# Will this change to a Trainium2 kernel pass its check?

The kernel runs 3 model parts in a row (lintf, moonenc, read2) on the 8 cores of one Trainium2 chip. It is written with Tile and Bass and kept as a source tree under src/, which a build step joins into one file. The check builds it, runs it in the instruction-level simulator with the race detector on, and compares the outputs with a reference. The source before the change passes.

## The change

~~~diff
--- a/src/read2/plan.py
+++ b/src/read2/plan.py
@@ -48,7 +48,7 @@
         self.wide = z.put("wide", [OWN, 8, OWN], BF)
         self.mixer = z.put("mixer", [P, OWN], BF)
         self.fin = z.put("fin", [OWN, D], BF)
-NAMES = ("pe", "ac", "dv", "po", "fp", "fd", "fa", "sc", "mx", "ex", "tn", "ev", "va", "acc", "peC", "acC", "dvC", "sent")
+NAMES = ("pe", "ac", "dv", "po", "fp", "fd", "fa", "sc", "mx", "ex", "tn", "ev", "va", "tot", "acc", "peC", "acC", "dvC", "sent")
 LANDS = ("h1", "pt0", "pt1", "h2", "st", "pk0", "pk1", "fin", "y0", "y1")
 class Marks:
     def __init__(self, tc):
--- a/src/read2/readout.py
+++ b/src/read2/readout.py
@@ -55,37 +55,41 @@
     if g >= 2:
         act.wait_ge(T.va, g - 1)
     act.activation(R.pT[:, g % 2].rearrange("p v t -> p (v t)"), out, AF.Copy).then_inc(T.ev, 1)
+def sums(K, g):
+    dve, R, T = K.dve, K.r, K.rm
+    total = R.stat[:, 1:2]
+    dve.wait_ge(T.ex, 1 if g == 0 else 2 * g + 1)
+    if g == 0:
+        dve.tensor_copy(total, R.gs[:, 0:1]).then_inc(T.tot, 1)
+        return
+    dve.wait_ge(T.tot, g)
+    dve.scalar_tensor_tensor(total, total, R.al[:, g : g + 1], R.gs[:, g : g + 1], OP.mult, OP.add).then_inc(T.tot, 1)
+    if g == C.GROUPS - 1:
+        dve.tensor_copy(R.stat[:, 0:1], R.nm[:, g : g + 1]).then_inc(T.tot, 1)
 def values(K, g):
     pe, dve, R, T = K.pe, K.dve, K.r, K.rm
-    total, final = R.stat[:, 1:2], g == C.GROUPS - 1
+    final, alpha = g == C.GROUPS - 1, R.al[:, g : g + 1]
     out = K.pairs[0 if final else 3][:, :, : C.HALF]
     pe.wait_ge(T.ev, g + 1)
     if g and not final:
-        pe.wait_ge(T.acc, 2 * g)
+        pe.wait_ge(T.acc, g)
     for n in range(2):
         pairs = [(R.pT[:, g % 2, v, :], R.tab[:, g * C.TILES + v, n * C.HALF : (n + 1) * C.HALF]) for v in range(C.TILES)]
         last = mm.chain(pe, out[:, n, :], pairs)
         if n or final:
             last.then_inc(T.va, 1)
-    if g == 0:
-        dve.wait_ge(T.ex, 1)
-        dve.tensor_copy(total, R.gs[:, 0:1]).then_inc(T.acc, 1)
-        dve.wait_ge(T.va, 1)
-        dve.tensor_copy(R.o[:], out).then_inc(T.acc, 1)
-        return
-    alpha = R.al[:, g : g + 1]
-    dve.wait_ge(T.ex, 2 * g + 1)
-    dve.wait_ge(T.acc, 2 * g)
-    dve.scalar_tensor_tensor(total, total, alpha, R.gs[:, g : g + 1], OP.mult, OP.add).then_inc(T.acc, 1)
+    dve.wait_ge(T.acc, g)
     if final:
-        dve.tensor_copy(R.stat[:, 0:1], R.nm[:, g : g + 1]).then_inc(T.acc, 1)
         pack = R.pack[:].rearrange("p (n c) -> p n c", n=2)
         for n in range(2):
             dve.wait_ge(T.va, g + 1 + n)
             dve.scalar_tensor_tensor(pack[:, n], R.o[:, n], alpha, out[:, n], OP.mult, OP.add).then_inc(T.acc, 1)
         return
     dve.wait_ge(T.va, g + 1)
-    dve.scalar_tensor_tensor(R.o[:], R.o[:], alpha, out, OP.mult, OP.add).then_inc(T.acc, 1)
+    if g == 0:
+        dve.tensor_copy(R.o[:], out).then_inc(T.acc, 1)
+    else:
+        dve.scalar_tensor_tensor(R.o[:], R.o[:], alpha, out, OP.mult, OP.add).then_inc(T.acc, 1)
 def run(K):
     rows(K)
     for g in range(2):
@@ -93,6 +97,7 @@
         running_max(K, g)
     weights(K, 0)
     turned(K, 0)
+    sums(K, 0)
     for g in range(C.GROUPS):
         if g + 2 < C.GROUPS:
             scores(K, g + 2)
@@ -100,15 +105,16 @@
         if g + 1 < C.GROUPS:
             weights(K, g + 1)
             turned(K, g + 1)
+            sums(K, g + 1)
         values(K, g)
     send(K)
 def send(K):
     pool, R, T = K.pool, K.r, K.rm
-    pool.wait_ge(T.acc, 2 * C.GROUPS)
+    pool.wait_ge(T.tot, C.GROUPS + 1)
     exchange.scatter(pool, R.stA[:], R.stat[:], T.land_st, T.sent, "R (S r) c -> S r R c", r=C.OWN)
     for n in range(2):
         at = slice(n * C.HALF, (n + 1) * C.HALF)
-        pool.wait_ge(T.acc, 2 * C.GROUPS + 1 + n)
+        pool.wait_ge(T.acc, C.GROUPS + n)
         mark = T.land_pk1 if n else T.land_pk0
         exchange.scatter(pool, R.pkA[:, at], R.pack[:, at], mark, T.sent, "R (S r) c -> S (R r) c", r=C.OWN)
 
~~~

## Review

The diff moves the running total out of values into a new function sums on its own semaphore tot, and lowers the counts on acc. This look opens src/read2/readout.py, the file of the second hunk. Which engine writes R.gs, R.al and R.nm, and behind which waits?

~~~text
$ cat -n src/read2/readout.py | sed -n '1,62p'
1	from src.common import banks, exchange, mm, softmax
2	from src.common.names import AF, OP, P
3	from src.read2 import config as C
4	def rows(K):
5	    pe, act, dve, R, T = K.pe, K.act, K.dve, K.r, K.rm
6	    pe.wait_ge(T.land_h2, 16)
7	    a, b = (banks.half(K.pairs, n) for n in (2, 3))
8	    x = R.h2A
9	    mm.turn(pe, K.c.ident, [(a[:, n * P : (n + 1) * P], x[:, n * P : (n + 1) * P]) for n in range(2)]).then_inc(T.pe, 1)
10	    last = [(b[64 * n : 64 * n + 64, 256:384], x[:, 512:]) for n in range(2)]
11	    mm.turn(pe, K.c.ident, [(b[:, n * P : (n + 1) * P], x[:, (n + 2) * P : (n + 3) * P]) for n in range(2)] + last).then_inc(T.pe, 1)
12	    dve.wait_ge(T.pe, 9)
13	    dve.tensor_copy(R.h2T[:, 0:2, :].rearrange("p b t -> p (b t)"), a[:, :256]).then_inc(T.dv, 1)
14	    act.wait_ge(T.pe, 10)
15	    act.activation(R.h2T[:, 2:5, :].rearrange("p b t -> p (b t)"), b[:, :384], AF.Copy).then_inc(T.ac, 1)
16	def scores(K, g):
17	    pe, R, T = K.pe, K.r, K.rm
18	    if g >= 2:
19	        pe.wait_ge(T.ex, 1 if g == 2 else 2 * (g - 2))
20	    out = [K.pairs[g % 2][:, n, :] for n in range(2)]
21	    for n in range(2):
22	        for b in range(4):
23	            if g == n == 0 and b % 2 == 0:
24	                pe.wait_ge(T.dv if b == 0 else T.ac, 16 if b == 0 else 4)
25	            mm.chain(pe, out[n], [(R.h2T[:, b, :], R.tabT[:, C.SLOT[g], b, n * 512 : (n + 1) * 512])], start=b == 0, stop=False)
26	    for n in range(2):
27	        half = slice(64 * n, 64 * n + 64)
28	        last = mm.chain(pe, out[n], [(R.h2T[half, 4, :], R.tab4[half, g, :])], start=False)
29	    last.then_inc(T.sc, 1)
30	def running_max(K, g):
31	    dve, R, T = K.dve, K.r, K.rm
32	    dve.wait_ge(T.sc, g + 1)
33	    out = R.nm if g == 0 else R.raw
34	    softmax.minus_max(dve, out[:, g : g + 1], K.pairs[g % 2][:]).then_inc(T.mx, 1)
35	    if g:
36	        dve.wait_ge(T.mx, 2 * g)
37	        dve.tensor_tensor(R.nm[:, g : g + 1], R.raw[:, g : g + 1], R.nm[:, g - 1 : g], OP.min).then_inc(T.mx, 1)
38	def weights(K, g):
39	    act, R, T = K.act, K.r, K.rm
40	    act.wait_ge(T.mx, 2 * g + 1)
41	    if g >= 2:
42	        act.wait_ge(T.tn, g - 1)
43	    pr = R.pr[:, g % 2, :].rearrange("p (n k) -> p n k", n=2)
44	    softmax.exps(act, pr, K.pairs[g % 2][:], R.nm[:, g : g + 1], R.gs[:, g : g + 1]).then_inc(T.ex, 1)
45	    if g:
46	        act.activation(R.al[:, g : g + 1], R.nm[:, g - 1 : g], AF.Exp, scale=-1.0, bias=R.nm[:, g : g + 1]).then_inc(T.ex, 1)
47	def turned(K, g):
48	    pe, act, R, T = K.pe, K.act, K.r, K.rm
49	    pe.wait_ge(T.ex, 1 if g == 0 else 2 * g)
50	    if g >= 2:
51	        pe.wait_ge(T.ev, g - 1)
52	    out = banks.half(K.pairs, 4 + g % 2)
53	    mm.turn(pe, K.c.ident, [(out[:, v * P : (v + 1) * P], R.pr[:, g % 2, v * P : (v + 1) * P]) for v in range(C.TILES)]).then_inc(T.tn, 1)
54	    act.wait_ge(T.tn, g + 1)
55	    if g >= 2:
56	        act.wait_ge(T.va, g - 1)
57	    act.activation(R.pT[:, g % 2].rearrange("p v t -> p (v t)"), out, AF.Copy).then_inc(T.ev, 1)
58	def values(K, g):
59	    pe, dve, R, T = K.pe, K.dve, K.r, K.rm
60	    total, final = R.stat[:, 1:2], g == C.GROUPS - 1
61	    out = K.pairs[0 if final else 3][:, :, : C.HALF]
62	    pe.wait_ge(T.ev, g + 1)
~~~

ACT writes R.gs and R.al under ex (lines 44 and 46) behind mx; R.nm comes from running_max on DVE under mx, its g=0 column through softmax.minus_max at line 34. Hazards so far: DVE would wait acc at count 0 for g=0, a new semaphore enters NAMES, R.stat is written and scattered earlier, possibly over live bytes. How does src/read2/plan.py, from the diff, place stat and stA and build the marks?

~~~text
$ cat -n src/read2/plan.py | sed -n '1,75p'
1	from src.common.arena import ZONES, Zone
2	from src.common.names import BF, F32, P
3	from src.read2.config import D, GROUPS, HID, KB, KP, OWN, TILES
4	class Plan:
5	    READOUT = ("stA", "pkA", "finA", "h2T", "pr", "pT", "o", "pack", "raw", "nm", "al", "gs", "stat", "cf", "cs", "small", "wide", "mixer", "fin")
6	    def __init__(self, nc, y):
7	        z = Zone(nc, "read", "r")
8	        self.gu = z.put("gu", [KP, KB, 2 * HID], BF)
9	        self.wd = z.put("wd", [KP, 2, D], BF)
10	        self.gain = z.put("gain", [OWN, 2, D], BF)
11	        self.h1A = z.put("h1A", [P, D], BF)
12	        self.ptA = z.put("ptA", [P, D], BF)
13	        self.h2A = z.put("h2A", [P, D], BF)
14	        self.stA = z.put("stA", [OWN, 8, 2], F32)
15	        self.tab = Zone(nc, "table", "r").put("tab", [P, GROUPS * TILES, D], BF)
16	        span = sum(ZONES[n][1] for n in ("mlp", "qkv", "x", "norm"))
17	        self.tabT = Zone(nc, "mlp", "r", span=span).put("tabT", [P, GROUPS, 4, 1024], BF)
18	        z = Zone(nc, "wo", "r")
19	        self.tab4 = z.put("tab4", [P, GROUPS, 512], BF)
20	        self.pkA = z.put("pkA", [P, D], BF)
21	        self.finA = z.put("finA", [P, D], BF)
22	        self.y = y[:OWN]
23	        z = Zone(nc, "turnw", "r")
24	        self.h1 = z.put("h1", [OWN, D], BF)
25	        self.hT = z.put("hT", [KP, KB, P], BF)
26	        self.th = z.put("th", [P, HID], F32)
27	        self.hid = z.put("hid", [P, HID], BF)
28	        self.hidT = z.put("hidT", [KP, 2, P], BF)
29	        self.part = z.put("part", [P, D], BF)
30	        self.h2 = z.put("h2", [OWN, D], BF)
31	        self.h2T = z.put("h2T", [P, 5, P], BF)
32	        self.pr = z.put("pr", [P, 2, 1024], BF)
33	        self.pT = z.put("pT", [P, 2, TILES, P], BF)
34	        self.o = z.put("o", [P, 2, D // 2], F32)
35	        self.pack = z.put("pack", [P, D], BF)
36	        self.st = z.put("st", [OWN, 2, 6], F32)
37	        self.mv = z.put("mv", [OWN, 2], F32)
38	        self.ms = z.put("ms", [OWN, 1], F32)
39	        self.rstd = z.put("rstd", [OWN, 1], F32)
40	        self.raw = z.put("raw", [P, 8], F32)
41	        self.nm = z.put("nm", [P, 8], F32)
42	        self.al = z.put("al", [P, 8], F32)
43	        self.gs = z.put("gs", [P, 8], F32)
44	        self.stat = z.put("stat", [P, 2], F32)
45	        self.cf = z.put("cf", [OWN, 8], F32)
46	        self.cs = z.put("cs", [OWN, 8], F32)
47	        self.small = z.put("small", [OWN, 8], F32)
48	        self.wide = z.put("wide", [OWN, 8, OWN], BF)
49	        self.mixer = z.put("mixer", [P, OWN], BF)
50	        self.fin = z.put("fin", [OWN, D], BF)
51	NAMES = ("pe", "ac", "dv", "po", "fp", "fd", "fa", "sc", "mx", "ex", "tn", "ev", "va", "acc", "peC", "acC", "dvC", "sent")
52	LANDS = ("h1", "pt0", "pt1", "h2", "st", "pk0", "pk1", "fin", "y0", "y1")
53	class Marks:
54	    def __init__(self, tc):
55	        for n in NAMES:
56	            setattr(self, n, tc.alloc_semaphore("r_" + n))
57	        for n in LANDS:
58	            setattr(self, "land_" + n, tc.alloc_semaphore("r_land_" + n, fresh=True))
~~~

Plan puts stA in zone read after h2A, and stat in zone turnw after gs; Marks at lines 54-58 calls tc.alloc_semaphore per name, with fresh=True for the landing marks alone. The seat of each mark after va therefore may shift by one. Where in src/ is alloc_semaphore defined, who else calls it, and who frees or clears?

~~~text
$ grep -rnE 'alloc_semaphore|fresh|free_semaphore|sem_clear|clear_sem|semaphore|Marks\(' src
src/schedule.py:24:    K.made, K.vec, K.end, K.end2, K.gone, K.gone2 = (tc.alloc_semaphore(n) for n in ("made", "vec", "end", "end2", "gone", "gone2"))
src/schedule.py:25:    K.l, K.lm = LintfPlan(nc), LintfMarks(tc)
src/schedule.py:26:    K.m, K.mm = MoonencPlan(nc, K.l.y), MoonencMarks(tc)
src/schedule.py:27:    K.r, K.rm = Read2Plan(nc, K.m.y), Read2Marks(tc)
src/common/stream.py:3:    return [tc.alloc_semaphore(f"load{k}") for k in range(RING)]
src/common/stream.py:7:            marks, semaphore, count = name
src/common/stream.py:8:            queue.wait_ge(getattr(getattr(K, marks), semaphore), count)
src/moonenc/plan.py:39:            setattr(self, n, tc.alloc_semaphore("m_" + n))
src/moonenc/plan.py:40:        self.land_qkv = [tc.alloc_semaphore(f"m_land_qkv{l}", fresh=True) for l in range(2)]
src/moonenc/plan.py:42:        self.land_v = [tc.alloc_semaphore(f"m_land_v{l}", fresh=True) for l in range(2)]
src/moonenc/plan.py:43:        self.land_mix = [tc.alloc_semaphore(f"m_land_mix{l}", fresh=True) for l in range(2)]
src/moonenc/plan.py:45:        self.out_qkv0, self.out_qkv1, self.out_mix0, self.out_mix1 = (tc.alloc_semaphore(f"m_out{n}") for n in range(4))
src/read2/plan.py:56:            setattr(self, n, tc.alloc_semaphore("r_" + n))
src/read2/plan.py:58:            setattr(self, "land_" + n, tc.alloc_semaphore("r_land_" + n, fresh=True))
src/lintf/plan.py:48:            setattr(self, n, tc.alloc_semaphore("l_" + n, fresh=n == "ready"))
src/lintf/plan.py:50:            setattr(self, "land_" + n, tc.alloc_semaphore("l_land_" + n, fresh=True))
~~~

The callers are six marks at src/schedule.py:24, the three plan files and src/common/stream.py:3; no clear by those names was shown, and the definition of alloc_semaphore lies outside src/. This look opens src/schedule.py, named by that grep. In what order do the phases run, and does anything name the semaphores of read2?

~~~text
$ cat -n src/schedule.py | sed -n '12,91p'
12	from src.moonenc.plan import Marks as MoonencMarks
13	from src.moonenc.plan import Plan as MoonencPlan
14	from src.read2 import fill
15	from src.read2 import loads as read2_loads
16	from src.read2 import program as read2
17	from src.read2.config import FILL
18	from src.read2.plan import Marks as Read2Marks
19	from src.read2.plan import Plan as Read2Plan
20	def setup(tc, ins):
21	    nc = tc.nc
22	    K = SimpleNamespace(tc=tc, nc=nc, pe=nc.tensor, act=nc.scalar, dve=nc.vector, pool=nc.gpsimd, sp=nc.sync)
23	    K.pairs, K.ring, K.c = banks.place(nc), stream.ring(tc), Consts(nc)
24	    K.made, K.vec, K.end, K.end2, K.gone, K.gone2 = (tc.alloc_semaphore(n) for n in ("made", "vec", "end", "end2", "gone", "gone2"))
25	    K.l, K.lm = LintfPlan(nc), LintfMarks(tc)
26	    K.m, K.mm = MoonencPlan(nc, K.l.y), MoonencMarks(tc)
27	    K.r, K.rm = Read2Plan(nc, K.m.y), Read2Marks(tc)
28	    K.ins = {n: {k[len(n) + 1 :]: v for k, v in ins.items() if k.startswith(n + "_")} for n in ("lintf", "moonenc", "read2")}
29	    return K
30	def weights(K):
31	    loads = lintf_loads.loads(K.l, K.c, K.ins["lintf"]) | moonenc_loads.loads(K.m, K.c, K.ins["moonenc"]) | read2_loads.loads(K.r, K.ins["read2"])
32	    stream.run(K.act, K, order.EARLY, order.N, loads)
33	    stream.run(K.sp, K, order.FIRST, order.N, loads)
34	    pid = K.sp.partition_id()
35	    loads |= lintf_loads.own(K.l, K.ins["lintf"], pid) | moonenc_loads.own(K.c, K.ins["moonenc"], pid)
36	    stream.run(K.sp, K, order.OWN + order.REST, order.N, loads)
37	def spread_results(K, y0, y1):
38	    K.pool.wait_ge(K.rm.land_h2, 16)
39	    exchange.gather(K.pool, y0[:, :, :], K.l.y[:], K.rm.land_y0, K.rm.sent, "R p f -> S R p f")
40	    exchange.gather(K.pool, y1[:, :, :], K.m.y[:], K.rm.land_y1, K.rm.sent, "R p f -> S R p f")
41	    K.sp.wait_ge(K.rm.land_y0, 16)
42	    K.sp.wait_ge(K.rm.land_y1, 16)
43	    K.sp.sem_inc(K.gone, 1)
44	def placed(K):
45	    own = [getattr(K.r, n) for n in K.r.READOUT]
46	    found = []
47	    for plan in (K.c, K.l, K.m, K.r):
48	        for v in vars(plan).values():
49	            found += v if isinstance(v, list) else list(v.values()) if isinstance(v, dict) else [v]
50	    found = [t for t in found if hasattr(t, "alloc_name") and all(t is not o for o in own)]
51	    both = [K.c.ident, K.r.h2A, K.r.tab, K.r.tabT, K.r.tab4, *K.pairs]
52	    results = [K.l.y, K.m.y]
53	    layers = [t[:] for t in found + K.pairs if all(t is not y for y in results)]
54	    return layers, [t[:] for t in results], [t[:] for t in own + both if t is not K.r.finA]
55	def run(tc, ins, outs):
56	    K = setup(tc, ins)
57	    nc = tc.nc
58	    y = [nc.dram_tensor(f"y{n}_all", [8, 96, width], BF) for n, width in ((0, 1024), (1, 416))]
59	    layers, results, readout_only = placed(K)
60	    with tc.tile_critical(name="layers", done={(K.end, 1): layers, (K.gone, 1): [t[:, :, :] for t in y] + results}):
61	        K.act.preload_act_table(AF.Exp)
62	        weights(K)
63	        lintf.run(K)
64	        moonenc.run(K)
65	        read2.enter(K)
66	        fill.wait_all(K, K.pool, len(FILL))
67	        K.pool.sem_inc(K.end, 1)
68	        spread_results(K, *y)
69	    for n in range(2):
70	        nc.sync.dma_start(outs[n].rearrange("(i s r) c -> s i r c", s=8, r=16), y[n][:, :, :].rearrange("s (i r) c -> s i r c", r=16))
71	    tc.no_sync_barrier()
72	    with tc.tile_critical(name="readout", done={(K.end2, 1): readout_only, (K.gone2, 1): [K.r.finA[:]]}):
73	        read2.leave(K)
74	        K.sp.wait_ge(K.rm.land_fin, 16)
75	        K.sp.sem_inc(K.gone2, 1)
76	        for n, sends in (("qkv0", 2), ("qkv1", 2), ("mix0", 1), ("mix1", 1)):
77	            K.pool.wait_ge(getattr(K.mm, "out_" + n), 16 * sends)
78	        K.pool.wait_ge(K.rm.sent, 16 * 10)
79	        K.pool.sem_inc(K.end2, 1)
80	    nc.sync.dma_start(outs[2][:, :], K.r.finA[:])
~~~

Lines 55-79 of src/schedule.py show two critical sections, layers then readout; the end waits name sent at 160 and not acc or tot. Line 27 shows the marks of read2 allocated last of the three plans. Hazard: one more allocation may exceed a pool or reuse a seat. Where does lib/concourse define alloc_semaphore, its fresh argument and wait_ge?

~~~text
$ grep -rnE 'def (alloc_semaphore|wait_ge|tile_critical|_alloc_sem\w*|free_semaphore\w*)\b|fresh\b.*(bool|=)|[Oo]ut of semaphores|NUM_SEM\w*' lib/concourse
(library or docs, not printed)
~~~

The grep pointed to tile_rust.pyi lines 734-751, bass_primitives_rust.pyi line 206 and bass_core_rust.pyi line 1551. This look reads the first. Does a plain allocation draw on the same ids as one with fresh=True, so that one more mark before the landing marks of read2 could leave none, and how is exhaustion reported?

~~~text
$ cat -n lib/concourse/tile_rust.pyi | sed -n '728,755p'
(library or docs, not printed)
~~~

The stub gives a plain mark an id preferably freed by an earlier kernel of the same context and a fresh one an id outside the poison set; it states no size, so those lines do not settle exhaustion. From the diff: who else in src/ waits or increments acc, tot or land_st, touches stat or stA, fixes GROUPS, calls readout.run, or already waits at a count of 0?

~~~text
$ grep -rnE '\.acc\b|\.tot\b|land_st\b|\.stat\b|\.stA\b|GROUPS|readout\.|wait_ge\([^,]+, (0|g|l|n|k|i|2 \* [a-z])\)|wait_ge\([^,]+, [0-9]+ \* [a-z]\)' src
src/read2/config.py:3:GROUPS, TILES = 6, 8
src/read2/readout.py:36:        dve.wait_ge(T.mx, 2 * g)
src/read2/readout.py:60:    total, final = R.stat[:, 1:2], g == C.GROUPS - 1
src/read2/readout.py:64:        pe.wait_ge(T.acc, 2 * g)
src/read2/readout.py:72:        dve.tensor_copy(total, R.gs[:, 0:1]).then_inc(T.acc, 1)
src/read2/readout.py:74:        dve.tensor_copy(R.o[:], out).then_inc(T.acc, 1)
src/read2/readout.py:78:    dve.wait_ge(T.acc, 2 * g)
src/read2/readout.py:79:    dve.scalar_tensor_tensor(total, total, alpha, R.gs[:, g : g + 1], OP.mult, OP.add).then_inc(T.acc, 1)
src/read2/readout.py:81:        dve.tensor_copy(R.stat[:, 0:1], R.nm[:, g : g + 1]).then_inc(T.acc, 1)
src/read2/readout.py:85:            dve.scalar_tensor_tensor(pack[:, n], R.o[:, n], alpha, out[:, n], OP.mult, OP.add).then_inc(T.acc, 1)
src/read2/readout.py:88:    dve.scalar_tensor_tensor(R.o[:], R.o[:], alpha, out, OP.mult, OP.add).then_inc(T.acc, 1)
src/read2/readout.py:96:    for g in range(C.GROUPS):
src/read2/readout.py:97:        if g + 2 < C.GROUPS:
src/read2/readout.py:100:        if g + 1 < C.GROUPS:
src/read2/readout.py:107:    pool.wait_ge(T.acc, 2 * C.GROUPS)
src/read2/readout.py:108:    exchange.scatter(pool, R.stA[:], R.stat[:], T.land_st, T.sent, "R (S r) c -> S r R c", r=C.OWN)
src/read2/readout.py:111:        pool.wait_ge(T.acc, 2 * C.GROUPS + 1 + n)
src/read2/plan.py:3:from src.read2.config import D, GROUPS, HID, KB, KP, OWN, TILES
src/read2/plan.py:14:        self.stA = z.put("stA", [OWN, 8, 2], F32)
src/read2/plan.py:15:        self.tab = Zone(nc, "table", "r").put("tab", [P, GROUPS * TILES, D], BF)
src/read2/plan.py:17:        self.tabT = Zone(nc, "mlp", "r", span=span).put("tabT", [P, GROUPS, 4, 1024], BF)
src/read2/plan.py:19:        self.tab4 = z.put("tab4", [P, GROUPS, 512], BF)
src/read2/plan.py:44:        self.stat = z.put("stat", [P, 2], F32)
src/read2/loads.py:13:    for g in range(C.GROUPS):
src/read2/program.py:25:    readout.run(K)
src/read2/combine.py:6:    minus, sums = R.stA[:, :, 0], R.stA[:, :, 1]
src/read2/combine.py:8:    dve.wait_ge(T.land_st, 16)
~~~

GROUPS is 6, the acc users printed lie in readout.py, and src/read2/combine.py line 8 waits land_st 16 then uses stA. No wait at a literal 0 was printed, though the changed DVE wait on acc has 0 for g=0. Do the primitives stub and related library files say that a wait value must be positive, or state the pool's size?

~~~text
$ grep -rnE 'wait.{0,40}(>= ?1\b|> ?0\b|positive|non-?zero|of 0\b|value 0|<= ?0|zero)|(value|wait_value) (<=|<|==) ?[01]\b|semaphores? (pool|budget|ids|count)|[0-9]+ semaphores|free_semaphores|_semaphores_?(left|max)|reserved_sem' lib/concourse
(library or docs, not printed)
~~~

Those matches named no rule against a wait at 0 and no pool size; bacc.py lines 48 and 130 onward treat a shortage of ids. This look reads the wait_ge stub at bass_primitives_rust.pyi line 206, found by the earlier library grep. Does the stub accept a value of 0, or state any bound on the value?

~~~text
$ cat -n lib/concourse/bass_primitives_rust.pyi | sed -n '196,232p'
(library or docs, not printed)
~~~

From the diff, the rest of src/read2/readout.py decides the order of the engines. Does DVE meet running_max(g+2) before the new sums(g+1), and what stands first on Pool in send?

~~~text
$ cat -n src/read2/readout.py | sed -n '58,114p'
58	def values(K, g):
59	    pe, dve, R, T = K.pe, K.dve, K.r, K.rm
60	    total, final = R.stat[:, 1:2], g == C.GROUPS - 1
61	    out = K.pairs[0 if final else 3][:, :, : C.HALF]
62	    pe.wait_ge(T.ev, g + 1)
63	    if g and not final:
64	        pe.wait_ge(T.acc, 2 * g)
65	    for n in range(2):
66	        pairs = [(R.pT[:, g % 2, v, :], R.tab[:, g * C.TILES + v, n * C.HALF : (n + 1) * C.HALF]) for v in range(C.TILES)]
67	        last = mm.chain(pe, out[:, n, :], pairs)
68	        if n or final:
69	            last.then_inc(T.va, 1)
70	    if g == 0:
71	        dve.wait_ge(T.ex, 1)
72	        dve.tensor_copy(total, R.gs[:, 0:1]).then_inc(T.acc, 1)
73	        dve.wait_ge(T.va, 1)
74	        dve.tensor_copy(R.o[:], out).then_inc(T.acc, 1)
75	        return
76	    alpha = R.al[:, g : g + 1]
77	    dve.wait_ge(T.ex, 2 * g + 1)
78	    dve.wait_ge(T.acc, 2 * g)
79	    dve.scalar_tensor_tensor(total, total, alpha, R.gs[:, g : g + 1], OP.mult, OP.add).then_inc(T.acc, 1)
80	    if final:
81	        dve.tensor_copy(R.stat[:, 0:1], R.nm[:, g : g + 1]).then_inc(T.acc, 1)
82	        pack = R.pack[:].rearrange("p (n c) -> p n c", n=2)
83	        for n in range(2):
84	            dve.wait_ge(T.va, g + 1 + n)
85	            dve.scalar_tensor_tensor(pack[:, n], R.o[:, n], alpha, out[:, n], OP.mult, OP.add).then_inc(T.acc, 1)
86	        return
87	    dve.wait_ge(T.va, g + 1)
88	    dve.scalar_tensor_tensor(R.o[:], R.o[:], alpha, out, OP.mult, OP.add).then_inc(T.acc, 1)
89	def run(K):
90	    rows(K)
91	    for g in range(2):
92	        scores(K, g)
93	        running_max(K, g)
94	    weights(K, 0)
95	    turned(K, 0)
96	    for g in range(C.GROUPS):
97	        if g + 2 < C.GROUPS:
98	            scores(K, g + 2)
99	            running_max(K, g + 2)
100	        if g + 1 < C.GROUPS:
101	            weights(K, g + 1)
102	            turned(K, g + 1)
103	        values(K, g)
104	    send(K)
105	def send(K):
106	    pool, R, T = K.pool, K.r, K.rm
107	    pool.wait_ge(T.acc, 2 * C.GROUPS)
108	    exchange.scatter(pool, R.stA[:], R.stat[:], T.land_st, T.sent, "R (S r) c -> S r R c", r=C.OWN)
109	    for n in range(2):
110	        at = slice(n * C.HALF, (n + 1) * C.HALF)
111	        pool.wait_ge(T.acc, 2 * C.GROUPS + 1 + n)
112	        mark = T.land_pk1 if n else T.land_pk0
113	        exchange.scatter(pool, R.pkA[:, at], R.pack[:, at], mark, T.sent, "R (S r) c -> S (R r) c", r=C.OWN)
~~~

The stub states no bound on the value, so a wait at 0 stays open. Lines 99-103 put running_max(g+2) before the place of sums(g+1) on DVE, and lines 105-108 show the stat scatter first in send. Does lib/concourse use a wait at 0, or give a number for the semaphore pool?

~~~text
$ grep -rnE 'wait_ge\([^()]+, 0\)|(NUM|MAX)_SEM[A-Z]*|num_semaphores|max_semaphores|semaphores.{0,20}\b256\b|\b256\b.{0,20}semaphores|wait_value.{0,12}(> 0|>= 1|== 0|< 1)' lib/concourse
(library or docs, not printed)
~~~

Those lines showed no wait at 0 and gave budgets of custom communication kernels (80 in bii_rdh_invariant.py, 68 in ring_config.py), not the whole pool. This look lists the mark names in src/, from the allocating lines printed before, with variable wait counts. Does the kernel take many ids already, and does any existing wait reach a count of 0?

~~~text
$ grep -rnE '^(NAMES|LANDS|[A-Z]+) = \(?"|^RING|for n in \("|for n in NAMES|for [a-z]+ in .*: *$.*land|wait_ge\([^,]+, [^)]*\b(l|k|n|i|base|at|count|layer)\b[^)]*\)' src
src/main.py:2:EIGHT = ("core_a", "core_b", "hbm")
src/schedule.py:24:    K.made, K.vec, K.end, K.end2, K.gone, K.gone2 = (tc.alloc_semaphore(n) for n in ("made", "vec", "end", "end2", "gone", "gone2"))
src/schedule.py:28:    K.ins = {n: {k[len(n) + 1 :]: v for k, v in ins.items() if k.startswith(n + "_")} for n in ("lintf", "moonenc", "read2")}
src/schedule.py:77:            K.pool.wait_ge(getattr(K.mm, "out_" + n), 16 * sends)
src/common/stream.py:1:RING = 16
src/common/stream.py:12:            queue.wait_ge(K.ring[n % RING], 16 * (n // RING))
src/order.py:1:EARLY = ("l.g_a", "l.b_a", "l.g_m", "l.b_m")
src/order.py:7:OWN = ("l.xo", "m.cos", "m.sin")
src/moonenc/mlp.py:9:    K.pe.wait_ge(K.ring[n % RING], 16 * (n // RING + 1))
src/moonenc/mlp.py:20:        engine.wait_ge(T.peC, pe0 + n + 1)
src/moonenc/mlp.py:28:    pe.wait_ge(T.acC, l * C.AC_C + 1)
src/moonenc/mlp.py:54:        act.wait_ge(T.peC, l * C.PE_C + 6 + g)
src/moonenc/mlp.py:68:        pe.wait_ge(T.acC, l * C.AC_C + 4 + g)
src/moonenc/mlp.py:72:    dve.wait_ge(T.peC, l * C.PE_C + 9)
src/moonenc/project.py:9:    for n in ("cos", "sin"):
src/moonenc/project.py:10:        pool.wait_ge(K.ring[N["m." + n] % RING], 16 * (N["m." + n] // RING + 1))
src/moonenc/project.py:29:        act.wait_ge(T.peA, pe0 + 3 + n)
src/moonenc/project.py:45:        dve.wait_ge(T.dvA, dv0 + 8 + 2 * n)
src/moonenc/plan.py:35:NAMES = ("peA", "acA", "dvA", "poA", "peB", "acB", "dvB", "sc", "mx", "ex", "tn", "evd", "eva", "va", "peC", "acC", "dvC", "poC", "vec")
src/moonenc/plan.py:38:        for n in NAMES:
src/moonenc/normed.py:27:        engine.wait_ge(pe, pe0 + n + 1)
src/moonenc/attend.py:23:        pe.wait_ge(T.dvB, l * C.DV_B + 2 + i)
src/moonenc/attend.py:24:        pe.wait_ge(T.acB, l * C.AC_B + 1)
src/moonenc/attend.py:26:        pe.wait_ge(T.ex, 6 * l + i - 1)
src/moonenc/attend.py:32:    K.dve.wait_ge(K.mm.sc, 6 * l + i + 1)
src/moonenc/attend.py:36:    act.wait_ge(T.mx, 6 * l + i + 1)
src/moonenc/attend.py:38:        act.wait_ge(T.tn, 6 * l + i - 1)
src/moonenc/attend.py:43:    pe.wait_ge(T.ex, 6 * l + i + 1)
src/moonenc/attend.py:54:    engine.wait_ge(T.tn, 6 * l + i + 1)
src/moonenc/attend.py:56:        engine.wait_ge(T.va, 6 * l + i - 1)
src/moonenc/attend.py:72:    dve.wait_ge(T.ex, 6 * l + 6)
src/moonenc/attend.py:74:    dve.wait_ge(T.va, 6 * l + 6)
src/moonenc/attend.py:75:    dve.wait_ge(T.dvB, l * C.DV_B + 4)
src/moonenc/attend.py:78:    pool.wait_ge(T.dvB, l * C.DV_B + 5)
src/moonenc/program.py:11:        K.pool.wait_ge(K.mm.vec, 3 + n)
src/moonenc/program.py:18:        K.pool.wait_ge(getattr(K.lm, "out_" + n), 16 * sends)
src/moonenc/program.py:24:        K.dve.wait_ge(K.lm.y if l == 0 else T.dvC, 1 if l == 0 else C.DV_C)
src/read2/readout.py:84:            dve.wait_ge(T.va, g + 1 + n)
src/read2/readout.py:111:        pool.wait_ge(T.acc, 2 * C.GROUPS + 1 + n)
src/read2/mlp.py:8:    engine.wait_ge(K.ring[n % RING], 16 * (n // RING + 1))
(98 lines in all)
~~~

The grep shows RING 16, six marks in schedule.py and 19 names in moonenc, so the kernel takes many ids; the lintf names and the pool limit stayed unshown, as did an unguarded wait at 0. Both remain open, likely harmless. The orders of ex, tot, acc and va close on the printed lines. Does the check pass?

## Verdict

1. The change moves the stat updates ahead of values, counts them on tot, and leaves acc to R.o and pack.
2. R.gs and R.al were guarded by ex 2g+1 (readout.py 71, 77). sums keeps that wait, and DVE meets sums(g) before values(g), so alpha stays covered.
3. Counts: with GROUPS 6, tot reaches 6 totals plus one copy, 7, which Pool awaits. acc reaches 5 after the R.o writes, then 6 and 7 for pack; Pool awaits 6 and 7. PE awaits acc g, the count after values(g-1), as 2g was.
4. Deadlock: sums(g+1) waits for ACT weights(g+1), whose mx comes from running_max(g+1), earlier on DVE (93, 99). ACT stands behind turned(g), needing va g-1 from values(g-2), also earlier. No cycle.
5. Earlier stat bytes: the first write moves before running_max(2), but scores(2) waits ex 1 (19), as sums(0) does, so no protection against an older tenant is lost.
6. Earlier scatter: the acc and tot counts both come from DVE behind the same arrival, land_h2 (readout.py 6, 12), so the remote stA is ordered as before; combine.py 8 still waits land_st 16.
7. Open: one more semaphore id against an unseen limit, and DVE waiting acc 0 at g=0. No rule against either was found; 0 is likely met at once. The id weighs most and likely fits.

Forecast: passes.

## The check

~~~text
tile_stack_lintf_moonenc_read2.py: 41 modules, 1694 lines
Relative error of output 0 in the simulator: 3.094e-03
Relative error of output 1 in the simulator: 3.559e-03
Relative error of output 2 in the simulator: 8.811e-03
1 passed
~~~

## What the pass rests on

The check answered with 1 passed: the changed kernel builds and matches, so neither the extra mark nor the wait at 0 was refused. Candidates for the deciding guard are the ex wait in sums and the tot wait in send. How do the lines of sums in the changed readout.py read, and which waits stand between its writes and others?

~~~text
$ cat -n src/read2/readout.py | sed -n '58,120p'
58	def sums(K, g):
59	    dve, R, T = K.dve, K.r, K.rm
60	    total = R.stat[:, 1:2]
61	    dve.wait_ge(T.ex, 1 if g == 0 else 2 * g + 1)
62	    if g == 0:
63	        dve.tensor_copy(total, R.gs[:, 0:1]).then_inc(T.tot, 1)
64	        return
65	    dve.wait_ge(T.tot, g)
66	    dve.scalar_tensor_tensor(total, total, R.al[:, g : g + 1], R.gs[:, g : g + 1], OP.mult, OP.add).then_inc(T.tot, 1)
67	    if g == C.GROUPS - 1:
68	        dve.tensor_copy(R.stat[:, 0:1], R.nm[:, g : g + 1]).then_inc(T.tot, 1)
69	def values(K, g):
70	    pe, dve, R, T = K.pe, K.dve, K.r, K.rm
71	    final, alpha = g == C.GROUPS - 1, R.al[:, g : g + 1]
72	    out = K.pairs[0 if final else 3][:, :, : C.HALF]
73	    pe.wait_ge(T.ev, g + 1)
74	    if g and not final:
75	        pe.wait_ge(T.acc, g)
76	    for n in range(2):
77	        pairs = [(R.pT[:, g % 2, v, :], R.tab[:, g * C.TILES + v, n * C.HALF : (n + 1) * C.HALF]) for v in range(C.TILES)]
78	        last = mm.chain(pe, out[:, n, :], pairs)
79	        if n or final:
80	            last.then_inc(T.va, 1)
81	    dve.wait_ge(T.acc, g)
82	    if final:
83	        pack = R.pack[:].rearrange("p (n c) -> p n c", n=2)
84	        for n in range(2):
85	            dve.wait_ge(T.va, g + 1 + n)
86	            dve.scalar_tensor_tensor(pack[:, n], R.o[:, n], alpha, out[:, n], OP.mult, OP.add).then_inc(T.acc, 1)
87	        return
88	    dve.wait_ge(T.va, g + 1)
89	    if g == 0:
90	        dve.tensor_copy(R.o[:], out).then_inc(T.acc, 1)
91	    else:
92	        dve.scalar_tensor_tensor(R.o[:], R.o[:], alpha, out, OP.mult, OP.add).then_inc(T.acc, 1)
93	def run(K):
94	    rows(K)
95	    for g in range(2):
96	        scores(K, g)
97	        running_max(K, g)
98	    weights(K, 0)
99	    turned(K, 0)
100	    sums(K, 0)
101	    for g in range(C.GROUPS):
102	        if g + 2 < C.GROUPS:
103	            scores(K, g + 2)
104	            running_max(K, g + 2)
105	        if g + 1 < C.GROUPS:
106	            weights(K, g + 1)
107	            turned(K, g + 1)
108	            sums(K, g + 1)
109	        values(K, g)
110	    send(K)
111	def send(K):
112	    pool, R, T = K.pool, K.r, K.rm
113	    pool.wait_ge(T.tot, C.GROUPS + 1)
114	    exchange.scatter(pool, R.stA[:], R.stat[:], T.land_st, T.sent, "R (S r) c -> S r R c", r=C.OWN)
115	    for n in range(2):
116	        at = slice(n * C.HALF, (n + 1) * C.HALF)
117	        pool.wait_ge(T.acc, C.GROUPS + n)
118	        mark = T.land_pk1 if n else T.land_pk0
119	        exchange.scatter(pool, R.pkA[:, at], R.pack[:, at], mark, T.sent, "R (S r) c -> S (R r) c", r=C.OWN)
~~~

Line 61 is the ex wait in front of the reads of R.al and R.gs, line 65 orders the total with itself, and line 113 is the count that Pool needs before line 114 reads R.stat. Lowering that count by one leaves the copy at line 68 outside it. Does the race detector report the scatter against that copy?

The Pool wait on tot at line 113 asks for GROUPS + 1, that is 6 + 1 = 7. Six increments come from the totals and the seventh from the DVE copy of R.nm into R.stat column 0 at line 68. With the count lowered to 6, the scatter at line 114 may read R.stat while that copy is still pending, and the acc waits stand behind the scatter. The kernel should fail with a data race on stat, between the DVE write and the read of the Pool scatter.

~~~diff
--- a/src/read2/readout.py
+++ b/src/read2/readout.py
@@ -110,7 +110,7 @@
     send(K)
 def send(K):
     pool, R, T = K.pool, K.r, K.rm
-    pool.wait_ge(T.tot, C.GROUPS + 1)
+    pool.wait_ge(T.tot, C.GROUPS)
     exchange.scatter(pool, R.stA[:], R.stat[:], T.land_st, T.sent, "R (S r) c -> S r R c", r=C.OWN)
     for n in range(2):
         at = slice(n * C.HALF, (n + 1) * C.HALF)
~~~

The build should succeed and the simulator should stop with RaceCondition on stat: the DVE copy into column 0 and the Pool scatter's read are unordered. A data race is likely, not wrong values.

~~~text
tile_stack_lintf_moonenc_read2.py: 41 modules, 1694 lines
E   concourse.bass_interp.WorkerRaceCondition: Worker process crashed during simulation: 2 (exit code 1)
E   Worker 2 raised bass_rust.RaceCondition: Single-core race (core 1)
E   READ(timed_kernel/r_stat_197) without proper synchronization with prior op WRITE(timed_kernel/r_stat_197) which is DVE instruction #199, but this READ is only synchronized with DVE instructions through #198.
E   Prior Instruction I-2891 : DVE TensorCopy out=[dt.float32@timed_kernel/r_stat_197_set:[[2, 128], [1, 1]]] in=[dt.float32@timed_kernel/r_nm_194_set+5:[[8, 128], [1, 1]]]  update:S[r_tot]++1 layer=timed_kernel
E   Current Instruction I-2936 :  PL RemoteDMABroadcastHostgenTriggerAnt wait:S[end]>=1 out=[dt.float32@timed_kernel/r_stA_171_set:[[16, 16], [1, 16]]] in=[dt.float32@timed_kernel/r_stat_197_set:[[2, 128], [1, 2]]] contiguous_bytes=8 remote_sem=214 remote_sem_name=r_land_st local_sem_update=SyncUpdate(sync_type='semaphore', id=209, ant_name='r_sent', update_mode='sem-add-imm', update_value=16, update_reg=None) src_stride_d=4194304 src_stride_i=262144 src_stride_j=0 dst_stride_s=8 dst_stride_i=262144 dst_stride_j=0 dim_i=16 dim_j=1 dst_shared=False cce=0 cce_dtype=0 replica_group_size=8 port_peer_only=False  layer=timed_kernel
E   Prior WRITE AP: PhysicalAccessPattern(ap=[[2, 128], [1, 1]], offset=0, dtype=dt.float32, dynamic_ap_info=None, memref='timed_kernel/r_stat_197', memsetref='timed_kernel/r_stat_197_set', shape_register=None, bass_ap=None)
E   Current READ AP: PhysicalAccessPattern(ap=[[2, 16], [1, 2]], offset=0, dtype=dt.float32, dynamic_ap_info=None, memref='timed_kernel/r_stat_197', memsetref='timed_kernel/r_stat_197_set', shape_register=None, bass_ap=None)
E   Shadow view of prior WRITE:1881
E   Shadow view of current READ:1934
E   Prior Instruction Traceback:
E     File "test_sim_stack_lintf_moonenc_read2.py", line 1161, in test_tile_stack_lintf_moonenc_read2
E       _rtest()
E     File "test_sim_stack_lintf_moonenc_read2.py", line 867, in test_tile_stack_lintf_moonenc_read2
E       _ret = tile_stack_lintf_moonenc_read2_kernel(tc, ins, outs)
E     File "src/main.py:12, in tile_stack_lintf_moonenc_read2_kernel
E       schedule__run(tc, ins, outs)
E     File "src/schedule.py:73, in schedule__run
E       read2_program__leave(K)
E     File "src/read2/program.py:25, in read2_program__leave
E       read2_readout__run(K)
E     File "src/read2/readout.py:108, in read2_readout__run
E       read2_readout__sums(K, g + 1)
E     File "src/read2/readout.py:68, in read2_readout__sums
E       dve.tensor_copy(R.stat[:, 0:1], R.nm[:, g : g + 1]).then_inc(T.tot, 1)
E   Current Instruction Traceback:
E     File "test_sim_stack_lintf_moonenc_read2.py", line 1161, in test_tile_stack_lintf_moonenc_read2
E       _rtest()
E     File "test_sim_stack_lintf_moonenc_read2.py", line 867, in test_tile_stack_lintf_moonenc_read2
E       _ret = tile_stack_lintf_moonenc_read2_kernel(tc, ins, outs)
E     File "src/main.py:12, in tile_stack_lintf_moonenc_read2_kernel
E       schedule__run(tc, ins, outs)
E     File "src/schedule.py:73, in schedule__run
E       read2_program__leave(K)
E     File "src/read2/program.py:25, in read2_program__leave
E       read2_readout__run(K)
E     File "src/read2/readout.py:110, in read2_readout__run
E       read2_readout__send(K)
E     File "src/read2/readout.py:114, in read2_readout__send
E       common_exchange__scatter(pool, R.stA[:], R.stat[:], T.land_st, T.sent, "R (S r) c -> S r R c", r=read2_config__OWN)
E     File "src/common/exchange.py:2, in common_exchange__scatter
E       return pool.remote_dma_broadcast_einops(dst, src, remote_sem=recv, local_sem=local, rearrange=pattern, sizes=sizes or None)
E     File "concourse/bass.py", line 830, in remote_dma_broadcast_einops
E   caused by RuntimeError: in instruction I-2936: OpDebugInfo(OpDebugInfoData { op_name: None, tensorizer_id: None, filename: Some("tile_stack_lintf_moonenc_read2.py"), lineno: Some(281), bass_funcname: Some("common_exchange__scatter"), kernel_name: Some("test_tile_stack_lintf_moonenc_read2:timed_kernel"), 
1 failed
~~~

## Why

In src/read2/readout.py the change counts the writes of R.stat on tot: six totals for GROUPS = 6, then the copy of R.nm into column 0, seven in all. Pool waits for GROUPS + 1 before it scatters R.stat. The changed kernel passed; with that wait lowered to GROUPS, the run ended in RaceCondition on r_stat, where the scatter's read was synchronized with DVE through instruction #198 and the copy was #199. The runs isolate this count alone; the ex wait in sums, the tot wait before each later total and the acc waits were not removed. Before the change and in the version that passed, Pool's count before the scatter included the copy into R.stat column 0, and the run whose count left that copy out failed with a data race.

Read before the verdict: src/read2/readout.py:1-62, src/read2/plan.py:1-75, src/schedule.py:12-91, lib/concourse/tile_rust.pyi:728-755, lib/concourse/bass_primitives_rust.pyi:196-232, src/read2/readout.py:58-114.
